# Will this change to a Trainium2 kernel pass its check?

The kernel runs 3 model parts in a row (aimv2, helium, llama1b) on the 8 cores of one Trainium2 chip. It is written with Tile and Bass and kept as a source tree under src/, which a build step joins into one file. The check builds it, runs it in the instruction-level simulator with the race detector on, and compares the outputs with a reference. The source before the change passes.

## The change

~~~diff
--- a/src/helium/qkv.py
+++ b/src/helium/qkv.py
@@ -27,9 +27,9 @@
     L.ends(A, dve=f"h_csr{part} h_qc{part}" + (f" h_rs{part} h_vb{part}" if first else ""))
 def sums(nc, A, L, R, part):
     v = A[f"h_vb{part}"]
-    for a, b in ((0, 2), (2, 3)):
-        rope.sums(nc, A, L, R, part, a, b, 0)
+    for a, b, on in ((0, 2, "act"), (2, 3, "dve")):
+        rope.sums(nc, A, L, R, part, a, b, on)
     evac.turned(nc, A, L, R, "act", [v[:, i * 128:(i + 1) * 128] for i in range(1 + part)], consts.get(A, "ident"),
                 128, 128, A["h_v"][:, part:2 * part + 1, :], "p (i e) -> p i e", e=128)
-    L.ends(A, pe=f"h_qc{part} h_vb{part} consts", act="h_qr h_v")
+    L.ends(A, pe=f"h_qc{part} h_vb{part} consts", act="h_v")
 
--- a/src/helium/rope.py
+++ b/src/helium/rope.py
@@ -26,11 +26,11 @@
     return L.dve.up(nc.vector.tensor_tensor(
         out=A[f"h_qc{part}"][:, :, a:b, :], in0=x.unsqueeze(1).to_broadcast((128, 2, b - a, w)),
         in1=A[f"h_csr{part}"][:, :, :].unsqueeze(2).to_broadcast((128, 2, b - a, w)), op=ALU.mult))
-def sums(nc, A, L, R, part, a, b, at):
+def sums(nc, A, L, R, part, a, b, on):
     w, bank = 128 * (1 + part), R.take(nc.tensor)
-    L.dve.hold(nc.tensor, at)
     out = A.f32(bank)[:, 0:(b - a) * w].rearrange("p (h t) -> p h t", h=b - a)
     x = A[f"h_qc{part}"]
     n = L.pe.up(pe.group(nc, out, ((consts.get(A, m), x[:, c, a:b, :]) for c, m in enumerate(("ident", "swap")))))
-    return evac.leave(nc, A, L, R, "act", bank, n, A["h_qr"][:, a:b, 128 * part:128 * part + w], out)
+    lane, _ = evac.leave(nc, A, L, R, on, bank, n, A["h_qr"][:, a:b, 128 * part:128 * part + w], out)
+    lane.last(A["h_qr"])
 
--- a/src/schedule.py
+++ b/src/schedule.py
@@ -36,6 +36,7 @@
         helium.factors(K, 0)
         helium.product(K, 0, 0)
         helium.rotate(K, 0, 0)
+        K.warm(3)
         helium.answer(K)
         helium.product(K, 0, 2)
         helium.rotate(K, 0, 2)
@@ -59,11 +60,11 @@
         helium.product(K, 1, 2)
         helium.rotate(K, 1, 2)
         helium.turn_weights(K, 0)
+        llama.place(K)
+        helium.sums(K, 1)
         helium.mix(K, 0)
         helium.send(K, 0)
-        llama.place(K)
-        helium.sums(K, 1)
-        K.warm(3)
+        K.warm(2)
         helium.scores(K, 1)
         helium.exponents(K, 1)
         helium.scores(K, 2)
@@ -75,13 +76,13 @@
         K.warm(4)
         helium.divide(K, 2)
         llama.keys(K, (2, 3))
-        helium.turn_weights(K, 2)
         helium.mix(K, 1)
         helium.send(K, 1)
+        helium.turn_weights(K, 2)
+        llama.keys(K, (4, 5))
         helium.mix(K, 2)
         helium.send(K, 2)
         aimv2.result(K)
-        llama.keys(K, (4, 5))
         llama.keys(K, (6, 7))
         K.warm(3)
         llama.scores(K)
~~~

## Review

The diff changes rope.sums so that it passes its argument on to evac.leave in place of "act" and the returned lane calls last on h_qr, and drops a hold on nc.tensor. What does the whole of rope.py look like before the change?

~~~text
$ cat -n src/helium/rope.py | sed -n '1,60p'
1	from concourse import mybir
2	from src.common import consts, evac, pe
3	ALU = mybir.AluOpType
4	def factors(nc, A, L, R, part, owners=slice(0, 8)):
5	    w, bank = 128 * (1 + part), R.take(nc.tensor)
6	    view = A.f32(bank)[:, 0:w].rearrange("p (i r t) -> p r i t", r=8, t=16)
7	    row = A[f"a_yrsA{part}"][:, :, :].rearrange("p r (i t) -> p r i t", t=16)
8	    n = L.pe.up(nc.tensor.matmul(view[:, owners, :, :], A["row1"][:, :], row[:, owners, :, :], start=True, stop=True))
9	    L.pe.last(A[f"a_yrsA{part}"], A["row1"])
10	    return bank, n
11	def tables(nc, A, L, R, part, factors, here):
12	    bank, n = factors
13	    first, w = 128 * part, here.stop - here.start
14	    L.pe.hold(nc.vector, n)
15	    return L.dve.up(nc.vector.tensor_tensor(
16	        out=A[f"h_csr{part}"][:, :, here], in0=A["h_csT"][:, :, first + here.start:first + here.stop],
17	        in1=A.f32(bank)[:, here].unsqueeze(1).to_broadcast((128, 2, w)), op=ALU.mult))
18	def copy(nc, A, L, R, part, factors, here):
19	    n = L.dve.up(nc.vector.tensor_copy(out=A[f"h_rs{part}"][:, here], in_=A.f32(factors[0])[:, here]))
20	    R.free(factors[0], L.dve)
21	    return n
22	def products(nc, A, L, part, bank, at, a, b):
23	    w = 128 * (1 + part)
24	    L.pe.hold(nc.vector, at)
25	    x = A.f32(bank)[:, 0:(b - a) * w].rearrange("p (h t) -> p h t", h=b - a)
26	    return L.dve.up(nc.vector.tensor_tensor(
27	        out=A[f"h_qc{part}"][:, :, a:b, :], in0=x.unsqueeze(1).to_broadcast((128, 2, b - a, w)),
28	        in1=A[f"h_csr{part}"][:, :, :].unsqueeze(2).to_broadcast((128, 2, b - a, w)), op=ALU.mult))
29	def sums(nc, A, L, R, part, a, b, at):
30	    w, bank = 128 * (1 + part), R.take(nc.tensor)
31	    L.dve.hold(nc.tensor, at)
32	    out = A.f32(bank)[:, 0:(b - a) * w].rearrange("p (h t) -> p h t", h=b - a)
33	    x = A[f"h_qc{part}"]
34	    n = L.pe.up(pe.group(nc, out, ((consts.get(A, m), x[:, c, a:b, :]) for c, m in enumerate(("ident", "swap")))))
35	    return evac.leave(nc, A, L, R, "act", bank, n, A["h_qr"][:, a:b, 128 * part:128 * part + w], out)
~~~

Old rope.py lines 29-35 show sums taking at, holding nc.tensor on the vector lane, and leaving by "act" into h_qr. Following h_qr, h_qc, leave and rope.sums from the diff: who calls sums, who defines evac.leave, and who reads or writes h_qr and h_qc in the tree?

~~~text
$ grep -rnE 'h_qr|h_qc|rope\.sums|def leave|def last|def ends|def hold|def turned|def take|def free|helium\.sums' src
src/aimv2/stages.py:69:    def last():
src/aimv2/qkv.py:16:def leave(nc, A, L, R, held, h, name, on, at):
src/schedule.py:43:        helium.sums(K, 0)
src/schedule.py:65:        helium.sums(K, 1)
src/common/stream.py:22:    def hold(self, engine, *keys):
src/common/lanes.py:9:    def hold(self, engine, n):
src/common/lanes.py:13:    def last(self, *tensors):
src/common/lanes.py:22:    def ends(self, A, **names):
src/common/evac.py:9:def leave(nc, A, L, R, on, bank, at, out, in_, scale=1.0):
src/common/evac.py:19:def turned(nc, A, L, R, on, blocks, ident, rows, width, out, view=None, **sizes):
src/common/layout.py:8:     ("h_qc0", "h_vb0", "h_qc1", "h_vb1", "h_qr", "h_p0", "h_p1", "h_p2", "l_pT", "l_dg", "l_vx", "l_M", "l_kn", "l_a", "l_b")),
src/common/ring.py:6:    def take(self, engine):
src/common/ring.py:12:    def free(self, bank, lane):
src/helium/stages.py:27:        L.ends(A, pe="h_qr consts")
src/helium/rope.py:27:        out=A[f"h_qc{part}"][:, :, a:b, :], in0=x.unsqueeze(1).to_broadcast((128, 2, b - a, w)),
src/helium/rope.py:33:    x = A[f"h_qc{part}"]
src/helium/rope.py:35:    return evac.leave(nc, A, L, R, "act", bank, n, A["h_qr"][:, a:b, 128 * part:128 * part + w], out)
src/helium/plan.py:9:    ("h_qr", (128, 3, 384), BF), ("h_v", (128, 3, 128), BF),
src/helium/plan.py:14:    TENSORS += [(f"h_rs{_p}", (128, _n), F32), (f"h_csr{_p}", (128, 2, _n), F32), (f"h_qc{_p}", (128, 2, 3, _n), BF), (f"h_vb{_p}", (128, _n), BF)]
src/helium/attend.py:7:        nc.tensor.matmul(s[:, 0:n], A["h_qr"][:, 1 + h, tok], A["h_qr"][:, 0, 0:n], start=True, stop=False)
src/helium/qkv.py:27:    L.ends(A, dve=f"h_csr{part} h_qc{part}" + (f" h_rs{part} h_vb{part}" if first else ""))
src/helium/qkv.py:31:        rope.sums(nc, A, L, R, part, a, b, 0)
src/helium/qkv.py:34:    L.ends(A, pe=f"h_qc{part} h_vb{part} consts", act="h_qr h_v")
~~~

The grep showed rope.sums called at qkv.py line 31 alone, with at 0, h_qr written at rope.py line 35 and read at attend.py line 7, and hold, last and ends defined in src/common/lanes.py. What do hold, last and ends do with the counters and the tiles' release?

~~~text
$ cat -n src/common/lanes.py | sed -n '1,60p'
1	from contextlib import contextmanager
2	class Lane:
3	    def __init__(self, home, name):
4	        self.home, self.sem, self.n, self.seen = home, home.tc.alloc_semaphore(name), 0, {}
5	    def up(self, ins, by=1):
6	        ins.then_inc(self.sem, by)
7	        self.n += by
8	        return self.n
9	    def hold(self, engine, n):
10	        if n > self.seen.get(engine.engine, 0):
11	            engine.wait_ge(self.sem, n)
12	            self.seen[engine.engine] = n
13	    def last(self, *tensors):
14	        self.home.done.setdefault((self.sem, self.n), []).extend(t[:] for t in tensors)
15	class Lanes:
16	    def __init__(self, tc, loads):
17	        self.tc, self.done = tc, None
18	        self.pe, self.act, self.dve, self.pool = (Lane(self, n) for n in ("pe", "act", "dve", "pool"))
19	        self.loads = [Lane(self, f"load{i}") for i in range(loads)]
20	    def engine(self, nc, on):
21	        return (nc.vector, self.dve) if on == "dve" else (nc.scalar, self.act)
22	    def ends(self, A, **names):
23	        for lane, text in names.items():
24	            if text:
25	                getattr(self, lane).last(*(A[name] for name in text.split()))
26	    @contextmanager
27	    def section(self, name):
28	        lanes = [self.pe, self.act, self.dve, self.pool, *self.loads]
29	        for lane in lanes:
30	            lane.n, lane.seen = 0, {}
31	        self.done = {}
32	        with self.tc.tile_critical(name=name, done=self.done):
33	            yield
34	            for lane in lanes:
35	                if lane.n:
36	                    self.done.setdefault((lane.sem, lane.n), [])
37	        self.done = None
~~~

lanes.py lines 9-14 showed that hold with 0 issues no wait and that last files tensors under (semaphore, count); lines 32-36 pass that dictionary as done to tile_critical. Hazard one: h_qr now sits under both the act and dve semaphores. What does evac.leave return, and on which engine and lane does it write and free the bank?

~~~text
$ cat -n src/common/evac.py | sed -n '1,45p'
1	from concourse import mybir
2	from src.common import pe
3	COPY = mybir.ActivationFunctionType.Copy
4	def copy(nc, L, on, out, in_, scale=1.0):
5	    if on == "act":
6	        return L.act.up(nc.scalar.activation(out=out, in_=in_, func=COPY, scale=scale))
7	    assert scale == 1.0
8	    return L.dve.up(nc.vector.tensor_copy(out=out, in_=in_))
9	def leave(nc, A, L, R, on, bank, at, out, in_, scale=1.0):
10	    engine, lane = L.engine(nc, on)
11	    L.pe.hold(engine, at)
12	    n = copy(nc, L, on, out, in_, scale)
13	    R.free(bank, lane)
14	    return lane, n
15	def product(nc, A, L, R, on, pairs, rows, columns, out):
16	    bank = R.take(nc.tensor)
17	    psum = A.f32(bank)[0:rows, 0:columns]
18	    return leave(nc, A, L, R, on, bank, L.pe.up(pe.group(nc, psum, pairs)), out, psum)
19	def turned(nc, A, L, R, on, blocks, ident, rows, width, out, view=None, **sizes):
20	    bank = R.take(nc.tensor)
21	    psum = A.f32(bank)[0:rows, 0:len(blocks) * width]
22	    at = L.pe.up(pe.turn(nc, [psum[:, c * width:(c + 1) * width] for c in range(len(blocks))], blocks, ident))
23	    return leave(nc, A, L, R, on, bank, at, out, psum.rearrange(view, **sizes) if view else psum)
~~~

The same lines of lanes.py leave open how the library treats one tensor filed under two semaphores, which is hazard one. Where does the library define tile_critical and use the done argument that lanes.py line 32 hands over?

~~~text
$ grep -rnE 'tile_critical|\bdone\b' lib/concourse
(library or docs, not printed)
~~~

evac.py lines 9-14 showed that leave waits on pe for the chosen engine, copies on its lane and frees the bank on that lane. The library grep pointed to tile_rust.pyi, with done at lines 849-854. Hazard one stays open: what does tile_critical promise about a tensor filed under two semaphore counts?

~~~text
$ cat -n lib/concourse/tile_rust.pyi | sed -n '849,912p'
(library or docs, not printed)
~~~

Those stub lines of tile_rust.pyi give only the signature of tile_critical, so they did not show what it promises about a tensor under two counts. The docs likely state it. Which pages in docs/ describe done= for tile_critical and how its keys and tensors are treated?

~~~text
$ grep -rnE 'done=|`done`|(tile_critical.*(done|finish|semaphore))' docs
(library or docs, not printed)
~~~

The docs grep showed, at 02-tile.md line 147, that a tile filed under several keys counts as finished once each is reached, so the double filing itself is sound. Lines 149-160 add conditions. What does Tile order at a section's entry and between sections with done, for h_qr and the banks freed on another lane?

~~~text
$ cat -n docs/trainium-docs/programming-models/02-tile.md | sed -n '133,166p'
(library or docs, not printed)
~~~

Hazard two comes from evac.py line 13: the second bank of sums is now freed on the dve lane. In src/common/ring.py, found by the grep for take and free, what wait does take issue for a bank, and how are the banks filed across sections?

~~~text
$ cat -n src/common/ring.py | sed -n '1,40p'
1	class Ring:
2	    def __init__(self, A, banks):
3	        self.A, self.unused, self.credit = A, list(banks), {}
4	    def open(self):
5	        self.credit = {}
6	    def take(self, engine):
7	        bank = self.unused.pop(0)
8	        if bank in self.credit:
9	            lane, n = self.credit.pop(bank)
10	            lane.hold(engine, n)
11	        return bank
12	    def free(self, bank, lane):
13	        if bank in self.unused:
14	            self.unused.remove(bank)
15	        self.unused.append(bank)
16	        self.credit[bank] = (lane, lane.n)
17	        lane.last(self.A.banks[bank])
~~~

Hazard three is the schedule: warm moves and sums now runs ahead of mix. What is the order of calls in src/schedule.py, including the place of llama.place, llama.keys, turn_weights, mix and send?

~~~text
$ cat -n src/schedule.py | sed -n '1,80p'
1	from src.aimv2 import plan as a_plan
2	from src.aimv2 import stages as aimv2
3	from src.common import consts, kit
4	from src.helium import loads as h_loads
5	from src.helium import plan as h_plan
6	from src.helium import stages as helium
7	from src.llama1b import loads as l_loads
8	from src.llama1b import plan as l_plan
9	from src.llama1b import stages as llama
10	def run(tc, ins, outs):
11	    K = kit.Kit(tc, ins, (consts.TENSORS, a_plan.TENSORS, h_plan.TENSORS, l_plan.TENSORS),
12	                a_plan.RECEIVED + h_plan.RECEIVED + l_plan.RECEIVED)
13	    with K.exchanges():
14	        aimv2.attention(K)
15	        aimv2.output(K)
16	        aimv2.up(K, 0, ((("q", (6,)),), (("q", (7,)),), (("k", (0, 1)),)), 0, h_loads.raw("v"), h_loads.output(0, 1))
17	        K.X.settle("mix")
18	        aimv2.down(K, "0", folds=(("k", (2, 3)),))
19	        aimv2.up(K, 1, ((("k", (4, 5, 6)),), (("k", (7,)), ("v", (0, 1, 2))), ()), 0, h_loads.output(2, 3), l_loads.weights("v"))
20	        aimv2.close(K, 0)
21	        aimv2.down(K, "10", (0,), (("v", (3,)),))
22	        aimv2.factor(K, 0)
23	        aimv2.down(K, "10", (1,), (("v", (4, 5)),))
24	        aimv2.down(K, "11", folds=(("v", (6, 7)),))
25	        helium.touch(K)
26	        llama.side(K, 1)
27	        aimv2.up(K, 2, ((), (), ()), 0, l_loads.weights("q", "k"), chunks=(0, 1))
28	        helium.scout(K, aimv2.between)
29	        aimv2.close(K, 1)
30	        aimv2.down(K, "2", (0,))
31	        aimv2.factor(K, 1)
32	        aimv2.down(K, "2", (1,))
33	        llama.side(K, 0)
34	        llama.tables(K)
35	        helium.residual(K, (0,))
36	        helium.factors(K, 0)
37	        helium.product(K, 0, 0)
38	        helium.rotate(K, 0, 0)
39	        helium.answer(K)
40	        helium.product(K, 0, 2)
41	        helium.rotate(K, 0, 2)
42	        K.warm(2)
43	        helium.sums(K, 0)
44	        helium.factors(K, 1)
45	        K.warm(4)
46	        helium.scores(K, 0, l_loads.cache("K"))
47	        helium.product(K, 1, 0)
48	        helium.exponents(K, 0)
49	        llama.gain(K)
50	        helium.divide(K, 0)
51	        helium.rotate(K, 1, 0)
52	        aimv2.close(K, 2)
53	        K.X.settle("parts")
54	        for c in range(3):
55	            aimv2.gather(K, c)
56	        llama.project(K, l_loads.cache("V"), l_loads.output)
57	        llama.turn(K)
58	        aimv2.rows(K)
59	        helium.product(K, 1, 2)
60	        helium.rotate(K, 1, 2)
61	        helium.turn_weights(K, 0)
62	        helium.mix(K, 0)
63	        helium.send(K, 0)
64	        llama.place(K)
65	        helium.sums(K, 1)
66	        K.warm(3)
67	        helium.scores(K, 1)
68	        helium.exponents(K, 1)
69	        helium.scores(K, 2)
70	        helium.exponents(K, 2)
71	        helium.divide(K, 1)
72	        llama.keys(K, (0, 1))
73	        K.warm(5)
74	        helium.turn_weights(K, 1)
75	        K.warm(4)
76	        helium.divide(K, 2)
77	        llama.keys(K, (2, 3))
78	        helium.turn_weights(K, 2)
79	        helium.mix(K, 1)
80	        helium.send(K, 1)
~~~

Line 153 of 02-tile.md makes each body instruction wait for earlier work on its tensors, ring.py lines 8-17 credit a bank to its freeing lane, and schedule.py lines 59-80 gave the order up to send(K, 1), with warm(3) behind sums and llama.place behind send. Which sections wrap sums, scores, turn_weights, mix and send, and what do they list?

~~~text
$ cat -n src/helium/stages.py | sed -n '1,80p'
1	from src.helium import attend as attention
2	from src.helium import output as projection
3	from src.helium import qkv
4	from src.helium import scout as scouting
5	def scout(K, between):
6	    with K.section("helium_scout") as (nc, A, L, W, R):
7	        scouting.run(nc, A, L, R, *between(nc, A, L, R))
8	    K.X.move(K.A["h_scoutA"][:, :, :, :], K.A["h_scout"][:, :, :], repeat="R p h t -> S p R h t")
9	def factors(K, p):
10	    with K.section(f"helium_factors{p}") as (nc, A, L, W, R):
11	        qkv.factors(nc, A, L, R, p)
12	def product(K, p, first):
13	    with K.section(f"helium_product{p}{first}") as (nc, A, L, W, R):
14	        K.kept[p, first] = qkv.product(nc, A, L, R, p, first)
15	def rotate(K, p, first):
16	    with K.section(f"helium_rotate{p}{first}") as (nc, A, L, W, R):
17	        qkv.rotate(nc, A, L, R, p, first, K.kept.pop((p, first)))
18	def sums(K, p):
19	    with K.section(f"helium_sums{p}") as (nc, A, L, W, R):
20	        qkv.sums(nc, A, L, R, p)
21	def touch(K):
22	    with K.section("helium_touch") as (nc, A, L, W, R):
23	        scouting.touch(nc, A, L)
24	def scores(K, i, *loads):
25	    with K.section(f"helium_scores{i}") as (nc, A, L, W, R):
26	        K.kept["scores", i] = attention.scores(nc, A, L, R, i)
27	        L.ends(A, pe="h_qr consts")
28	        if loads:
29	            K.start(L, *loads)
30	def exponents(K, i):
31	    with K.section(f"helium_exponents{i}") as (nc, A, L, W, R):
32	        attention.exponents(nc, A, L, R, i, K.kept.pop(("scores", i)))
33	        L.ends(A, act=f"h_p{i} h_stat{i}", dve=f"h_stat{i}")
34	def divide(K, i):
35	    with K.section(f"helium_divide{i}") as (nc, A, L, W, R):
36	        attention.divide(nc, A, L, i)
37	        L.ends(A, dve=f"h_p{i} h_stat{i}")
38	def turn_weights(K, i):
39	    with K.section(f"helium_turn{i}") as (nc, A, L, W, R):
40	        attention.turn(nc, A, L, R, i)
41	        L.ends(A, pe=f"h_p{i} consts", act=f"h_pT{i}", dve=f"h_pT{i}" if i == 2 else "")
42	def mix(K, i):
43	    with K.section(f"helium_mix{i}") as (nc, A, L, W, R):
44	        attention.mix(nc, A, L, R, i)
45	        L.ends(A, pe=f"h_v h_pT{i}")
46	def send(K, i):
47	    K.X.move(K.A[f"h_mixA{i}"][:, :, :, :], K.A[f"h_mix{i}"][:, :, :], repeat="R p h t -> S p R h t")
48	def residual(K, blocks):
49	    with K.section("helium_residual") as (nc, A, L, W, R):
50	        for i in blocks:
51	            projection.residual(nc, A, L, R, i, "dve" if i else "act")
52	def answer(K):
53	    with K.section("helium_answer") as (nc, A, L, W, R):
54	        projection.scout(nc, A, L, R)
55	    K.X.move(K.A["h_x3A"][:, :, :, :], K.A["h_x3"][:, :, :], repeat="R p n t -> S p R n t")
56	def output(K, i):
57	    with K.section(f"helium_output{i}") as (nc, A, L, W, R):
58	        projection.block(nc, A, L, R, i, "dve" if i else "act")
59	def result(K, i):
60	    y1 = K.A[f"h_y1A{i}"]
61	    K.X.to_first(y1[:, :, :], lambda r: [(y1[:, r, :], K.A[f"h_y1{i}"][:, :])])
~~~

stages.py lines 18-45 put sums, scores, turn and mix in sections of their own; turn(2) already lists h_pT2 under act and dve. Still open: bytes shared between what llama.place writes and what mix reads now that place precedes it, ring size, and warm. Which lines place h_pT, h_v and h_mix, and define warm, place and the ring?

~~~text
$ grep -rnE 'h_pT|h_mix|"h_v"|place\(|l_vx|def warm|^     \(|Ring\(|tok = |tok\]|warm\(nc' src
src/aimv2/stages.py:36:        pe.warm(nc, A, L, 1)
src/aimv2/stages.py:49:        pe.warm(nc, A, L, 15)
src/aimv2/front.py:4:    pe.warm(nc, A, L, 16)
src/aimv2/front.py:11:    pe.warm(nc, A, L, 3)
src/aimv2/front.py:46:        pe.warm(nc, A, L, 1)
src/aimv2/attend.py:29:    tok = slice(i * 128, (i + 1) * 128)
src/aimv2/attend.py:31:    return L.pe.up(pe.group(nc, out, ((A["a_v"][:, j, :], A["a_pT"][:, j, tok]) for j in range(4))))
src/aimv2/qkv.py:13:        pairs = ((hT[:, k, tok], w[:, k, :]) if name == "v" else (w[:, k, :], hT[:, k, tok]) for k in range(8))
src/schedule.py:64:        llama.place(K)
src/common/kit.py:11:        self.W, self.R = stream.Stream(self.nc, self.A, self.L), ring.Ring(self.A, range(7))
src/common/kit.py:18:    def warm(self, count, *loads):
src/common/kit.py:20:            pe.warm(nc, A, L, count)
src/common/arena.py:13:    def place(self, name, shape, dtype=BF):
src/common/arena.py:25:                    self.place(name, *todo.pop(name))
src/common/arena.py:29:            self.place(name, shape, dtype)
src/common/layout.py:3:     ("a_sil0", "a_sil1", "a_sil2", "a_hid0", "a_hid1", "a_hid2", "l_V", "l_wq", "l_wk", "l_wv", "l_wkv")),
src/common/layout.py:8:     ("h_qc0", "h_vb0", "h_qc1", "h_vb1", "h_qr", "h_p0", "h_p1", "h_p2", "l_pT", "l_dg", "l_vx", "l_M", "l_kn", "l_a", "l_b")),
src/common/layout.py:9:    (("l_K0", "l_K1"), ("h_pT1", "h_pT2", "l_p")),
src/common/layout.py:10:    (("a_wg", "a_wu", "a_wd"), ("l_qk", "l_v", "h_rs1", "h_csr1", "h_x21", "h_x22", "h_pT0")),
src/common/pe.py:11:def warm(nc, A, L, count, width=512):
src/build.py:20:    return SRC.parent / (module.replace(".", "/") + ".py")
src/build.py:47:        self.prefix = "" if name == "src.main" else name.removeprefix("src.").replace(".", "_") + "__"
src/build.py:181:    def place(name):
src/build.py:186:                place(x)
src/build.py:191:            place(name)
src/build.py:195:        where.append((len(out), name.replace(".", "/") + ".py"))
src/llama1b/stages.py:28:def place(K):
src/llama1b/stages.py:30:        rope.place(nc, A, L, R)
src/llama1b/mix.py:12:        nc.tensor.matmul(o[rows, 0:32], A["l_vx"][:, par, :], diagonal[:, par, :, :], start=True, stop=False)
src/llama1b/mix.py:27:    L.ends(A, pe="l_V l_pT l_vx l_dg", act="l_M", dve="l_M")
src/llama1b/rope.py:17:def place(nc, A, L, R):
src/llama1b/rope.py:36:    evac.leave(nc, A, L, R, "act", other, v, A["l_vx"][:, :, :], vx.unsqueeze(1).to_broadcast((64, 2, 64)))
src/llama1b/rope.py:38:    L.act.last(A["l_vx"])
src/llama1b/plan.py:10:    ("l_vx", (64, 2, 64), BF), ("l_stat", (64, 8), F32), ("l_p", (64, 512), BF), ("l_pT", (128, 4, 64), BF),
src/helium/stages.py:41:        L.ends(A, pe=f"h_p{i} consts", act=f"h_pT{i}", dve=f"h_pT{i}" if i == 2 else "")
src/helium/stages.py:45:        L.ends(A, pe=f"h_v h_pT{i}")
src/helium/stages.py:47:    K.X.move(K.A[f"h_mixA{i}"][:, :, :, :], K.A[f"h_mix{i}"][:, :, :], repeat="R p h t -> S p R h t")
src/helium/output.py:28:        last = nc.tensor.matmul(out, A[f"h_mixA{i}"][:, j // 2, j % 2, :], A["h_wo"][:, j, :], start=False, stop=j == 15)
src/helium/output.py:31:    L.pe.last(A["h_wo"], A[f"h_mixA{i}"], A[f"h_x2{i}"], A["consts"])
src/helium/plan.py:9:    ("h_qr", (128, 3, 384), BF), ("h_v", (128, 3, 128), BF),
(51 lines in all)
~~~

The grep answered in part: kit.py line 11 gives the ring seven banks; layout.py line 8 lists l_vx beside h_qr, line 10 lists h_pT0, and line 9 sets h_pT1 and h_pT2 against l_K0 and l_K1. It did not show warm's bank, h_mix's placement or the tiles of llama.keys. Does the check agree that the changed kernel passes?

## Verdict

1. The change moves the second copy of rope.sums to the vector engine, drops hold(nc.tensor, 0), files h_qr after each copy, and reorders sections.
2. lanes.py lines 9-12 issue no wait for 0, so dropping that hold loses nothing.
3. Reading h_qr: before, qkv.py line 34 filed it under the final act count. Now it stands under act 1 and dve 1, each at its own copy (evac.py lines 9-14, lanes.py lines 13-14). 02-tile.md line 147 requires both keys, and line 153 makes the reader at attend.py line 7 wait. Closed.
4. Overwriting h_qr: stages.py line 27 files the scores' use under pe, and line 153 makes the new vector write wait for it. Closed.
5. Bank: evac.py line 11 holds the vector engine on pe; ring.py lines 8-17 credit and file the bank under dve. Closed.
6. Sums before mix(0): both touch h_v, and stages.py line 45 files the read while qkv.py line 34 files the write; line 153 speaks of earlier work on a tensor that a body accesses.
7. Place before mix(0): layout.py lists l_vx on line 8 and h_pT0 on line 10. Other writes of place were not read; open, likely harmless.
8. keys(4, 5) before mix(2): layout.py line 9 sets h_pT2 against l_K0 and l_K1. keys(4, 5) already followed turn_weights(2), so reads alone likely do no harm; its writes and warm's bank were not read and stay open.
9. The double filing weighs most and comes out ordered.

Forecast: passes.

## The check

~~~text
tile_stack_aimv2_helium_llama1b.py: 47 modules, 1579 lines
Relative error of output 0 in the simulator: 3.955e-03
Relative error of output 1 in the simulator: 6.253e-03
Relative error of output 2 in the simulator: 7.592e-03
1 passed
~~~

## What the pass rests on

The check passed, so the open points at place, keys and warm did no harm in this run; why is not shown. Safety likely rests on h_qr being filed under the vector lane as well, the new lane.last in rope.py. In attend.py, which the earlier grep gave as reader of h_qr, what stands between that read and the vector copy?

~~~text
$ cat -n src/helium/attend.py | sed -n '1,50p'
1	from src.common import consts, evac, pe, softmax
2	def scores(nc, A, L, R, i):
3	    n, tok, out = (i + 1) * 128, slice(i * 128, (i + 1) * 128), []
4	    for h in range(2):
5	        bank = R.take(nc.tensor)
6	        s = A.f32(bank)
7	        nc.tensor.matmul(s[:, 0:n], A["h_qr"][:, 1 + h, tok], A["h_qr"][:, 0, 0:n], start=True, stop=False)
8	        last = nc.tensor.matmul(s[:, tok], consts.get(A, "ident"), consts.get(A, "mask"), start=False, stop=True)
9	        L.pe.up(last)
10	        L.pe.last(A.banks[bank])
11	        out.append(bank)
12	    return out
13	def exponents(nc, A, L, R, i, banks):
14	    n, st = (i + 1) * 128, A[f"h_stat{i}"]
15	    for h, bank in enumerate(banks):
16	        s = A.f32(bank)[:, 0:n]
17	        m = softmax.peak(nc, L, s, st[:, 0, h:h + 1])
18	        L.dve.last(A.banks[bank])
19	        softmax.exponents(nc, L, s, A[f"h_p{i}"][:, h, :], st[:, 0, h:h + 1], st[:, 1, h:h + 1], m)
20	        R.free(bank, L.act)
21	def divide(nc, A, L, i):
22	    st = A[f"h_stat{i}"]
23	    softmax.inverse(nc, L, st[:, 1, :], st[:, 2, :])
24	    for h in range(2):
25	        softmax.weigh(nc, L, A[f"h_p{i}"][:, h, :], st[:, 2, h:h + 1])
26	def turn(nc, A, L, R, i):
27	    m, out = 2 * (i + 1), A[f"h_pT{i}"][:, :, :, :].rearrange("p j h t -> p (j h t)")
28	    for a in range(0, m, 4):
29	        blocks = range(a, min(a + 4, m))
30	        evac.turned(nc, A, L, R, "dve" if a else "act", [A[f"h_p{i}"][:, c % 2, (c // 2) * 128:(c // 2) * 128 + 128] for c in blocks],
31	                    consts.get(A, "ident"), 128, 128, out[:, a * 128:blocks[-1] * 128 + 128])
32	def mix(nc, A, L, R, i):
33	    bank = R.take(nc.tensor)
34	    out = A.f32(bank)[:, 0:256].rearrange("p (h t) -> p h t", h=2)
35	    n = L.pe.up(pe.group(nc, out, ((A["h_v"][:, j, :], A[f"h_pT{i}"][:, j, :, :]) for j in range(i + 1))))
36	    lane, _ = evac.leave(nc, A, L, R, "dve" if i == 2 else "act", bank, n, A[f"h_mix{i}"][:, :, :], out)
37	    lane.last(A[f"h_mix{i}"])
~~~

The same lane.last line is to be replaced by a call that files h_qr under act alone. What do the lines of sums in rope.py now hold?

~~~text
$ cat -n src/helium/rope.py | sed -n '28,38p'
28	        in1=A[f"h_csr{part}"][:, :, :].unsqueeze(2).to_broadcast((128, 2, b - a, w)), op=ALU.mult))
29	def sums(nc, A, L, R, part, a, b, on):
30	    w, bank = 128 * (1 + part), R.take(nc.tensor)
31	    out = A.f32(bank)[:, 0:(b - a) * w].rearrange("p (h t) -> p h t", h=b - a)
32	    x = A[f"h_qc{part}"]
33	    n = L.pe.up(pe.group(nc, out, ((consts.get(A, m), x[:, c, a:b, :]) for c, m in enumerate(("ident", "swap")))))
34	    lane, _ = evac.leave(nc, A, L, R, on, bank, n, A["h_qr"][:, a:b, 128 * part:128 * part + w], out)
35	    lane.last(A["h_qr"])
~~~

Between sums(K, 0) and scores(K, 0) stand factors and warm, and a bank wait there could carry a vector count to the tensor engine by chance. Which engines do factors, product, rotate and sums in qkv.py use?

~~~text
$ cat -n src/helium/qkv.py | sed -n '1,36p'
1	from concourse import mybir
2	from src.common import consts, evac, pe
3	from src.helium import rope
4	ALU = mybir.AluOpType
5	HEADS = (("h_fk", 0), ("h_fq", 0), ("h_fq", 128), ("h_fv", 0))
6	def product(nc, A, L, R, part, first):
7	    w, y, bank = 128 * (1 + part), A[f"a_yT{part}"], R.take(nc.tensor)
8	    for c in range(2):
9	        name, at = HEADS[first + c]
10	        out = A.f32(bank)[:, c * w:(c + 1) * w].rearrange("p (i r t) -> p r i t", r=8, t=16)
11	        last = pe.group(nc, out, ((A[name][:, k, at:at + 128], y[:, :, k, :].rearrange("p r (i t) -> p r i t", t=16)) for k in range(8)))
12	    L.pe.up(last)
13	    L.pe.last(A.banks[bank])
14	    L.ends(A, pe=f"a_yT{part} h_fq h_f{'v' if first else 'k'}")
15	    return bank
16	def factors(nc, A, L, R, part):
17	    rs, here = rope.factors(nc, A, L, R, part), slice(0, 128 * (1 + part))
18	    rope.tables(nc, A, L, R, part, rs, here)
19	    rope.copy(nc, A, L, R, part, rs, here)
20	    L.ends(A, dve=f"h_csT h_csr{part} h_rs{part}")
21	def rotate(nc, A, L, R, part, first, bank):
22	    w = 128 * (1 + part)
23	    rope.products(nc, A, L, part, bank, 0, first, first + (1 if first else 2))
24	    if first:
25	        L.dve.up(nc.vector.tensor_tensor(out=A[f"h_vb{part}"][:, :], in0=A.f32(bank)[:, w:2 * w], in1=A[f"h_rs{part}"][:, :], op=ALU.mult))
26	    R.free(bank, L.dve)
27	    L.ends(A, dve=f"h_csr{part} h_qc{part}" + (f" h_rs{part} h_vb{part}" if first else ""))
28	def sums(nc, A, L, R, part):
29	    v = A[f"h_vb{part}"]
30	    for a, b, on in ((0, 2, "act"), (2, 3, "dve")):
31	        rope.sums(nc, A, L, R, part, a, b, on)
32	    evac.turned(nc, A, L, R, "act", [v[:, i * 128:(i + 1) * 128] for i in range(1 + part)], consts.get(A, "ident"),
33	                128, 128, A["h_v"][:, part:2 * part + 1, :], "p (i e) -> p i e", e=128)
34	    L.ends(A, pe=f"h_qc{part} h_vb{part} consts", act="h_v")
~~~

qkv.py lines 28-34 put the copy of slice 2 on the vector engine, and attend.py line 7 reads that slice through h_qr[:, 1 + h, tok] at h = 1, in a later section. Nothing read so far in factors or scores makes the tensor engine wait for that copy except through h_qr's filing. Does the check still pass when h_qr is filed under act alone?

The filing of h_qr under the vector lane, rope.py line 35, guards the read at attend.py line 7: Tile derives the tensor engine's wait for the vector copy of h_qr slice 2 from that key. With h_qr filed under act alone, count 1 of act, reached by the copy of slices 0 and 1, lets the matmul of attend.py line 7 start at h = 1. That read has then no order with the vector copy, so the run should end in a data race between the vector write and the tensor read of h_qr.

~~~diff
--- a/src/helium/rope.py
+++ b/src/helium/rope.py
@@ -32,5 +32,5 @@
     x = A[f"h_qc{part}"]
     n = L.pe.up(pe.group(nc, out, ((consts.get(A, m), x[:, c, a:b, :]) for c, m in enumerate(("ident", "swap")))))
     lane, _ = evac.leave(nc, A, L, R, on, bank, n, A["h_qr"][:, a:b, 128 * part:128 * part + w], out)
-    lane.last(A["h_qr"])
+    L.act.last(A["h_qr"])
 
~~~

Data race: the race detector likely reports a RaceCondition on h_qr between the vector engine's copy of slice 2 in helium.sums and the tensor engine's matmul at attend.py line 7, likely in scores 0.

~~~text
tile_stack_aimv2_helium_llama1b.py: 47 modules, 1579 lines
E   concourse.bass_interp.WorkerRaceCondition: Worker process crashed during simulation: 1 (exit code 1), 3 (exit code 1), 6 (exit code 1), 7 (exit code 1)
E   Worker 1 raised bass_rust.RaceCondition: Single-core race (core 0)
E   READ(timed_kernel/h_qr_133) without proper synchronization with prior op WRITE(timed_kernel/h_qr_133) which is DVE instruction #128, but this READ is only synchronized with DVE instructions through #127.
E   Prior Instruction I-1707 : DVE TensorCopy wait:S[dve]>=127 out=[dt.bfloat16@timed_kernel/h_qr_133_set+768:[[1152, 128], [1, 128]]] in=[dt.float32@bank6_set:[[512, 128], [1, 128]]]  update:S[dve]++1 layer=timed_kernel
E   Current Instruction I-1734 :  PE Matmult out=[dt.float32@bank2_set:[[512, 128], [1, 128]]] in=[dt.bfloat16@timed_kernel/h_qr_133_set:[[1152, 128], [1, 128]], dt.bfloat16@timed_kernel/h_qr_133_set+768:[[1152, 128], [1, 128]]] start_tensor_calc=True stop_tensor_calc=False tile_size=(128, 128) tile_position=(0, 0)  layer=timed_kernel
E   Prior WRITE AP: PhysicalAccessPattern(ap=[[1152, 128], [1, 128]], offset=768, dtype=dt.bfloat16, dynamic_ap_info=None, memref='timed_kernel/h_qr_133', memsetref='timed_kernel/h_qr_133_set', shape_register=None, bass_ap=None)
E   Current READ AP: PhysicalAccessPattern(ap=[[1152, 128], [1, 128]], offset=768, dtype=dt.bfloat16, dynamic_ap_info=None, memref='timed_kernel/h_qr_133', memsetref='timed_kernel/h_qr_133_set', shape_register=None, bass_ap=None)
E   Shadow view of prior WRITE:962
E   Shadow view of current READ:962
E   Prior Instruction Traceback:
E     File "test_sim_stack_aimv2_helium_llama1b.py", line 1161, in test_tile_stack_aimv2_helium_llama1b
E       _rtest()
E     File "test_sim_stack_aimv2_helium_llama1b.py", line 867, in test_tile_stack_aimv2_helium_llama1b
E       _ret = tile_stack_aimv2_helium_llama1b_kernel(tc, ins, outs)
E     File "src/main.py:14, in tile_stack_aimv2_helium_llama1b_kernel
E       schedule__run(tc, ins, outs)
E     File "src/schedule.py:44, in schedule__run
E       helium_stages__sums(K, 0)
E     File "src/helium/stages.py:20, in helium_stages__sums
E       helium_qkv__sums(nc, A, L, R, p)
E     File "src/helium/qkv.py:31, in helium_qkv__sums
E       helium_rope__sums(nc, A, L, R, part, a, b, on)
E     File "src/helium/rope.py:34, in helium_rope__sums
E       lane, _ = common_evac__leave(nc, A, L, R, on, bank, n, A["h_qr"][:, a:b, 128 * part:128 * part + w], out)
E     File "src/common/evac.py:12, in common_evac__leave
E       n = common_evac__copy(nc, L, on, out, in_, scale)
E     File "src/common/evac.py:8, in common_evac__copy
E       return L.dve.up(nc.vector.tensor_copy(out=out, in_=in_))
E   Current Instruction Traceback:
E     File "test_sim_stack_aimv2_helium_llama1b.py", line 1161, in test_tile_stack_aimv2_helium_llama1b
E       _rtest()
E     File "test_sim_stack_aimv2_helium_llama1b.py", line 867, in test_tile_stack_aimv2_helium_llama1b
E       _ret = tile_stack_aimv2_helium_llama1b_kernel(tc, ins, outs)
E     File "src/main.py:14, in tile_stack_aimv2_helium_llama1b_kernel
E       schedule__run(tc, ins, outs)
E     File "src/schedule.py:47, in schedule__run
E       helium_stages__scores(K, 0, llama1b_loads__cache("K"))
E     File "src/helium/stages.py:26, in helium_stages__scores
E       K.kept["scores", i] = helium_attend__scores(nc, A, L, R, i)
E     File "src/helium/attend.py:7, in helium_attend__scores
E       nc.tensor.matmul(s[:, 0:n], A["h_qr"][:, 1 + h, tok], A["h_qr"][:, 0, 0:n], start=True, stop=False)
E   caused by RuntimeError: in instruction I-1734: OpDebugInfo(OpDebugInfoData { op_name: None, tensorizer_id: None, filename: Some("tile_stack_aimv2_helium_llama1b.py"), lineno: Some(952), bass_funcname: Some("helium_attend__scores"), kernel_name: Some("test_tile_stack_aimv2_helium_llama1b:timed_kernel"), 
E   (The other workers' errors are in this exception's `raised`, and on stderr.)
1 failed
~~~

## Why

In src/helium/rope.py, sums now copies slice 2 of h_qr on the vector engine, and lane.last files h_qr under the lane of each copy: act for slices 0 and 1, dve for slice 2. The changed kernel passed. With both calls filing h_qr under act instead, core 0 reported a RaceCondition: the matmul at attend.py line 7, in scores 0, was synchronized with DVE instructions through #127, while that copy was #128. The runs do not isolate the bank credits in ring.py or the moves in src/schedule.py.

The pattern to carry away: h_qr raced when it was not filed under the lane that copied slice 2, while the source before the change and the version that passed filed it under each lane that copied into it.

Read before the verdict: src/helium/rope.py:1-60, src/common/lanes.py:1-60, src/common/evac.py:1-45, lib/concourse/tile_rust.pyi:849-912, docs/trainium-docs/programming-models/02-tile.md:133-166, src/common/ring.py:1-40, src/schedule.py:1-80, src/helium/stages.py:1-80.
